# Will this change to a Trainium2 kernel pass its check?

The kernel runs 3 model parts in a row (gemma1b, dsv2, olmo1) on the 8 cores of one Trainium2 chip. It is written with Tile and Bass and kept as a source tree under src/, which a build step joins into one file. The check builds it, runs it in the instruction-level simulator with the race detector on, and compares the outputs with a reference. The source before the change passes.

## The change

~~~diff
--- a/src/common/exchange.py
+++ b/src/common/exchange.py
@@ -21,10 +21,10 @@
     phys = logical_to_physical_core_id(arm.logical - arm.logical % 8 + rank, arm.node_id_4)
     to = PhysicalAddress.from_phys(phys, node_id=arm.node_id_4)
     return to.pnc, to.rid, get_dma_mask_from_physical(int(arm) % 128, phys)
-def to_rank0(tc, every, mine):
+def to_rank0(tc, every, mine, stream):
     nc = tc.nc
     nc.sync.dma_start(every[0], mine)
-    with tc.collective(replica_groups=CHIP, shared_outs=[every[:]], sems=1, stream="rows") as cc:
+    with tc.collective(replica_groups=CHIP, shared_outs=[every[:]], sems=1, stream=stream) as cc:
         (arrived,) = cc.sems
         for arm in tc.SwitchCoreId(engines=[mybir.EngineType.Pool], n=128):
             rank = arm.logical % 8
--- a/src/common/stream.py
+++ b/src/common/stream.py
@@ -22,8 +22,8 @@
     def run(self, batches):
         for loads in batches:
             self.batch(*loads)
-def columns(tensor, source, count, dst=None):
+def pieces(tensor, source, cuts, dst=None):
     dst = tensor[:] if dst is None else dst
-    step = source.shape[2] // count
-    return [(tensor, source[:, :, at : at + step], dst[:, :, at : at + step]) for at in range(0, source.shape[2], step)]
+    edges = [0, *cuts, source.shape[1]]
+    return [(tensor, source[:, a:z, :], dst[:, a:z, :]) for a, z in zip(edges, edges[1:])]
 
--- a/src/dsv2/ffn.py
+++ b/src/dsv2/ffn.py
@@ -25,9 +25,9 @@
 def first(env, m):
     nc, b = env.nc, env.banks
     with env.lanes.section("dsv2.ffn", [m.hall2, m.gate, m.up, m.down, m.act, m.hida, m.hidb, m.parta, *b[:7]]) as s:
-        nc.gpsimd.memset(m.hida[:, 5, :], 0.0)
-        clear = s.pool.up(nc.gpsimd.memset(m.hidb[:, 5, :], 0.0))
-        nc.vector.wait_ge(s.pool.sem, clear)
+        nc.vector.memset(m.hida[:, 5, :], 0.0)
+        clear = s.dve.up(nc.vector.memset(m.hidb[:, 5, :], 0.0))
+        nc.vector.wait_ge(s.dve.sem, clear)
         ready = _lift(nc, s, m, b[0:3], TILES_ROWS, m.hida, 0, FIRST, env.stream.tick)
         nc.scalar.preload_act_table_set(LOG_EXP)
         _lower(nc, s, m, b[3:7], range(TILES), m.hida, m.parta, ready, 8 * FIRST)
--- a/src/dsv2/layer.py
+++ b/src/dsv2/layer.py
@@ -1,8 +1,8 @@
-from src.common.stream import columns
+from src.common.stream import pieces
 def rows(env, name):
     return env.ins["dsv2_" + name].rearrange("(k p) n -> p k n", p=128)
 def attention_loads(env, m):
-    return [[(w, rows(env, name))] for w, name in ((m.wkv, "w_kv"), (m.wq, "w_q"), (m.lift, "w_lift"), (m.wo, "w_o"))]
+    return {name: [(w, rows(env, name))] for w, name in ((m.wkv, "w_kv"), (m.wq, "w_q"), (m.lift, "w_lift"), (m.wo, "w_o"))}
 def pack(env, m):
     nc = env.nc
     with env.lanes.section("dsv2.pack", [m.wq, m.wkv, m.wqr, m.wkr]) as s:
@@ -12,10 +12,8 @@
         s.pool.up(nc.gpsimd.tensor_copy(m.wqr[:].rearrange("p k (h e) -> p k h e", h=2), q))
 def lift_loads(env, m):
     body = lambda t: t[:, : 16 * 684].rearrange("p (k n) -> p k n", k=16)
-    return [[(m.gate, rows(env, "w_gate"), body(m.gate))], columns(m.up, rows(env, "w_up"), 2, body(m.up))]
+    return [*pieces(m.gate, rows(env, "w_gate"), (4, 8, 12), body(m.gate)), (m.up, rows(env, "w_up"), body(m.up))]
 def lower_loads(env, m):
     down = env.ins["dsv2_w_down"]
-    body = down[:640, :].rearrange("(k p) n -> p k n", p=128)
-    parts = [*columns(m.down, body, 4, m.down[:, :5, :]), (m.down, down[640:, :], m.down[:44, 5, :])]
-    return [parts[:2], parts[2:]]
+    return [(m.down, down[:640, :].rearrange("(k p) n -> p k n", p=128), m.down[:, :5, :]), (m.down, down[640:, :], m.down[:44, 5, :])]
 
--- a/src/dsv2/output.py
+++ b/src/dsv2/output.py
@@ -7,6 +7,6 @@
     with lanes.section("dsv2.rows", [m.y1t, c.ident, m.nat, b[4], b[5]]) as s:
         leave.rows(nc, s, b[4:6], c.ident, lambda k: m.y1t[:, k, :], OWN, TILES, m.nat)
     every = nc.dram_tensor("y1_all", [8, OWN, WIDTH], BF16)
-    to_rank0(tc, every, m.nat[:OWN, :])
+    to_rank0(tc, every, m.nat[:OWN, :], "y1")
     return every, lambda: nc.sync.dma_start(out.rearrange("(j c) d -> c j d", c=8), every[:, :, :])
 
--- a/src/dsv2/plan.py
+++ b/src/dsv2/plan.py
@@ -37,12 +37,12 @@
     "hall2": (A + 3328, [128, 8, 16, 32], BF16),
     "act": (A + 34560, [128, 3, 208], F32),
     "hida": (A + 19744, [128, 6, 48], BF16),
-    "hidb": (A + 20736, [128, 6, 208], BF16),
+    "hidb": (A, [128, 6, 208], BF16),
     "parta": (A + 23232, [128, 8, 16, 6], BF16),
     "sumsa": (A + 24768, [128, 8, 16, 6], BF16),
     "partb": (A + 37920, [128, 8, 16, 26], BF16),
     "sumsb": (A + 44576, [128, 8, 16, 26], BF16),
     "y1t": (A + 51232, [128, 16, 32], BF16),
-    "nat": (A + 26304, [128, 2048], BF16),
+    "nat": (A + 37088, [128, 2048], BF16),
 }
 
--- a/src/gemma1b/layer.py
+++ b/src/gemma1b/layer.py
@@ -1,12 +1,10 @@
-from src.common.stream import columns
 from src.gemma1b.config import HIDDEN_TILES
 def rows(env, name):
     return env.ins["gemma1b_" + name].rearrange("(k p) n -> p k n", p=128)
 def attention_loads(env, m):
     return [[(w, rows(env, name))] for w, name in ((m.wk, "w_k"), (m.wv, "w_v"), (m.wq, "w_q"), (m.wo, "w_o"))]
 def lift_loads(env, m):
-    up = columns(m.up, rows(env, "w_up"), 2)
-    return [[(m.gate, rows(env, "w_gate"))], [up[0]], [up[1]]]
+    return [[(m.gate, rows(env, "w_gate"))], [(m.up, rows(env, "w_up"))]]
 def lower_loads(env, m):
     down = env.ins["gemma1b_w_down"]
     full = len(HIDDEN_TILES) - 1
--- a/src/gemma1b/output.py
+++ b/src/gemma1b/output.py
@@ -2,11 +2,12 @@
 from src.common.arena import BF16
 from src.common.exchange import to_rank0
 from src.gemma1b.config import OWN, TILES, WIDTH
-def run(env, m, out):
-    tc, nc, lanes, c, b = env.tc, env.nc, env.lanes, env.c, env.banks
-    with lanes.section("gemma.rows", [c.y0t, c.ident, m.nat, b[4], b[5]]) as s:
-        leave.rows(nc, s, b[4:6], c.ident, lambda k: c.y0t[:, k, :], OWN, TILES, m.nat)
-    every = nc.dram_tensor("y0_all", [8, OWN, WIDTH], BF16)
-    to_rank0(tc, every, m.nat[:OWN, :])
-    return lambda: nc.sync.dma_start(out.rearrange("(j c) d -> c j d", c=8), every[:, :, :])
+def rows(env, m):
+    c, b = env.c, env.banks
+    with env.lanes.section("gemma.rows", [c.y0t, c.ident, m.nat, b[4], b[5]]) as s:
+        leave.rows(env.nc, s, b[4:6], c.ident, lambda k: c.y0t[:, k, :], OWN, TILES, m.nat)
+def send(env, m, out):
+    every = env.nc.dram_tensor("y0_all", [8, OWN, WIDTH], BF16)
+    to_rank0(env.tc, every, m.nat[:OWN, :], "y0")
+    return lambda: env.nc.sync.dma_start(out.rearrange("(j c) d -> c j d", c=8), every[:, :, :])
 
--- a/src/gemma1b/plan.py
+++ b/src/gemma1b/plan.py
@@ -46,6 +46,6 @@
     "sumsb": (A + 49792, [128, 8, 9, 16], BF16),
     "fold": (A + 11520, [128, 9, 32], F32),
     "fsq": (A + 12672, [128, 9, 32], BF16),
-    "nat": (A + 47008, [128, 1152], BF16),
+    "nat": (A + 26304, [128, 1152], BF16),
 }
 
--- a/src/gemma1b/queries.py
+++ b/src/gemma1b/queries.py
@@ -9,6 +9,8 @@
         for part in range(2):
             for k in range(TILES):
                 last = nc.tensor.matmul(b[5 + part][:, :Q], m.wq[:, k, 128 * part : 128 * part + 128], m.hq[:, :, k, :], start=k == 0, stop=k == TILES - 1)
+                if part + k == 0:
+                    env.stream.tick()
             ready.append(s.pe.up(last))
         lo, hi = b[5][:, :Q], b[6][:, :Q]
         view = lambda ap: ap.rearrange("p (c t) -> p c t", c=8)
--- a/src/olmo1/layer.py
+++ b/src/olmo1/layer.py
@@ -1,11 +1,11 @@
 def loads(env, m):
     rows = lambda name: env.ins["olmo1_" + name].rearrange("(k p) n -> p k n", p=128)
     cache = lambda name: env.ins["olmo1_" + name].rearrange("b h s e -> s (b h) e")
-    wo = rows("w_o")
-    return [[load] for load in (
-        (m.k, cache("k_past")),
-        (m.wq, rows("w_q")), (m.wk, rows("w_k")), (m.wv, rows("w_v")),
-        (m.v, cache("v_past")),
-        (m.wo0, wo[:, 0:8, :]), (m.wo1, wo[:, 8:16, :]),
-    )]
+    k, wo = cache("k_past"), rows("w_o")
+    return {
+        "k0": [(m.k, k[:, :48, :], m.k[:, :48, :])], "k1": [(m.k, k[:, 48:, :], m.k[:, 48:, :])],
+        "qkv": [(m.wq, rows("w_q")), (m.wk, rows("w_k")), (m.wv, rows("w_v"))],
+        "v": [(m.v, cache("v_past"))],
+        "wo": [(m.wo0, wo[:, 0:8, :]), (m.wo1, wo[:, 8:16, :])],
+    }
 
--- a/src/schedule.py
+++ b/src/schedule.py
@@ -41,24 +41,26 @@
     o = env.arena.lay("olmo", o_plan.TABLE)
     t = setup.place(nc, env.arena)
     with tc.manual_schedule():
-        gemma_attention(env, g, t)
-        more = gemma_ffn(env, g, d)
-        dsv2_attention(env, d, g, more)
-        store0 = dsv2_out(env, d, g, o, outs)
+        gemma_attention(env, g, d, t)
+        gemma_ffn(env, g, d)
+        dsv2_attention(env, d, g)
+        dsv2_out(env, d, g, o)
         d_ffn.first(env, d)
         env.stream.gate()
-        env.stream.run(o_layer.loads(env, o)[2:])
-        y1, store1 = tail(env, d, o, outs)
+        more = o_layer.loads(env, o)
+        env.stream.batch(*more["k1"])
+        env.stream.batch(*more["qkv"])
+        store0, y1, store1 = tail(env, g, d, o, outs, more)
         o_output.clear(env, o)
         on_rank0(tc, lambda: (store0(), o_output.residual(env, o, y1), store1()))
         o_output.finish(env, o, outs[2])
-def gemma_attention(env, g, t):
-    nc, tc = env.nc, env.tc
+def gemma_attention(env, g, d, t):
+    nc, tc, stream = env.nc, env.tc, env.stream
     setup.load_first(nc, env.ins, env.c, t)
     pid = nc.sync.partition_id()
     g_entry.load(nc, env.ins, g, pid)
     setup.load_own(nc, env.ins, env.c, t, pid)
-    env.stream.run(g_layer.attention_loads(env, g))
+    stream.run(g_layer.attention_loads(env, g))
     nc.scalar.preload_act_table_set(LOG_EXP)
     with Round(tc, [g.hq[:], g.kvall[:], g.ysums[:], g.hall[:]]) as r:
         setup.fill_first(nc, env.lanes, env.arena, env.c, t)
@@ -69,27 +71,31 @@
         setup.load_rest(nc, env.ins, env.c, t)
         setup.mask(nc, env.lanes, env.c, t)
         g_queries.run(env, g)
-        env.stream.gate()
-        env.stream.run(g_layer.lift_loads(env, g))
+        stream.gate()
+        stream.run(g_layer.lift_loads(env, g))
         g_scores.run(env, g)
         g_mix.run(env, g)
         r.scatter(2, g.yhead[:])
         g_attn_out.run(env, g)
-        env.stream.gate()
-        env.stream.run(g_layer.lower_loads(env, g))
+        stream.gate()
+        more = d_layer.attention_loads(env, d)
+        stream.batch(*more["w_o"], *more["w_lift"])
         r.gather(3, g.h2[:])
         setup.fill_rest(nc, env.lanes, env.arena, env.c, t)
 def gemma_ffn(env, g, d):
+    stream = env.stream
     g_ffn.lift(env, g)
-    env.stream.gate()
-    env.stream.run(d_layer.attention_loads(env, d))
+    stream.gate()
+    stream.run(g_layer.lower_loads(env, g))
+    more = d_layer.attention_loads(env, d)
+    stream.batch(*more["w_kv"])
+    stream.batch(*more["w_q"])
     d_ffn.prepare(env, d)
-    first, *more = d_layer.lift_loads(env, d)
-    env.stream.batch(*first)
+    stream.batch(d_layer.lift_loads(env, d)[0])
     g_ffn.lower(env, g)
-    return more
-def dsv2_attention(env, d, g, more):
-    nc, tc = env.nc, env.tc
+def dsv2_attention(env, d, g):
+    nc, tc, stream = env.nc, env.tc, env.stream
+    more = d_layer.lift_loads(env, d)
     with Round(tc, [g.sumsa[:], d.hall[:], d.latall[:]]) as r:
         r.scatter(0, g.parta[:])
         d_layer.pack(env, d)
@@ -97,8 +103,8 @@
         g_ffn.lift_piece(env, g, 0, 4)
         nc.scalar.preload_act_table_set(LOG_EXP)
         g_fold.run(env, g, second=False)
-        env.stream.gate()
-        env.stream.run(more)
+        stream.gate()
+        stream.batch(*more[1:3])
         d_entry.run(env, d)
         r.gather(1, d.h[:])
         d_latent.run(env, d)
@@ -107,26 +113,25 @@
         g_ffn.lift_piece(env, g, 4, 7)
         nc.scalar.preload_act_table_set(LOG_EXP)
         d_queries.run(env, d)
-        env.stream.gate()
+        stream.gate()
+        stream.batch(*more[3:])
         d_ffn.prepare_lower(env, d)
-        env.stream.run(d_layer.lower_loads(env, d))
+        stream.batch(*d_layer.lower_loads(env, d))
         d_keys.run(env, d)
     d_scores.run(env, d)
     d_mix.run(env, d)
-def dsv2_out(env, d, g, o, outs):
+def dsv2_out(env, d, g, o):
     with Round(env.tc, [d.sums[:], d.hall2[:], g.sumsb[:]]) as r:
         r.scatter(0, d.part[:])
-        env.stream.run(o_layer.loads(env, o)[:1])
         g_ffn.lower_piece(env, g, 0, 9)
         r.scatter(2, g.partb[:])
         d_attn_out.run(env, d)
         env.stream.gate()
-        env.stream.run(o_layer.loads(env, o)[1:2])
+        env.stream.batch(*o_layer.loads(env, o)["k0"])
         r.gather(1, d.h[:])
         o_cache.run(env, o, 0, 48)
         g_fold.run(env, g, second=True)
-    return g_output.run(env, g, outs[0])
-def tail(env, d, o, outs):
+def tail(env, g, d, o, outs, more):
     nc, tc = env.nc, env.tc
     with Round(tc, [d.sumsa[:], o.hall[:], o.mixall[:], d.sumsb[:]]) as r:
         r.scatter(0, d.parta[:])
@@ -134,8 +139,12 @@
         d_ffn.lift_piece(env, d, 0, 2)
         nc.scalar.preload_act_table_set(LOG_EXP)
         d_fold.run(env, d, second=False)
+        env.stream.gate()
+        env.stream.batch(*more["v"])
+        env.stream.batch(*more["wo"])
         o_entry.run(env, o, d.y1t)
         r.gather(1, o.h[:])
+        g_output.rows(env, g)
         nc.scalar.preload_act_table_set(SILU)
         d_ffn.lift_piece(env, d, 2, 6)
         nc.scalar.preload_act_table_set(LOG_EXP)
@@ -148,5 +157,6 @@
         r.gather(2, o.mix[:])
         d_fold.run(env, d, second=True)
         o_output.project(env, o)
-    return d_output.run(env, d, outs[1])
+    store0 = g_output.send(env, g, outs[0])
+    return store0, *d_output.run(env, d, outs[1])
 
~~~

## Review

The diff gives to_rank0 a stream argument and sends gemma rows and dsv2 rows at the end of tail under the names y0 and y1 instead of the shared name rows. This look at the file of the first hunk asks which semaphores, queues and waits the collective in to_rank0 uses.

~~~text
$ cat -n src/common/exchange.py | sed -n '1,80p'
1	from concourse import mybir
2	from concourse.libnrt import get_dma_mask_from_physical, logical_to_physical_core_id, PhysicalAddress
3	CHIP = [list(range(8))]
4	class Round:
5	    def __init__(self, tc, into):
6	        self.tc, self.into = tc, into
7	    def __enter__(self):
8	        self.ctx = self.tc.collective(replica_groups=CHIP, shared_outs=self.into, sems=len(self.into))
9	        self.cc = self.ctx.__enter__()
10	        return self
11	    def __exit__(self, *exc):
12	        return self.ctx.__exit__(*exc)
13	    def _send(self, i, mine, **how):
14	        count = self.cc.remote_dma_broadcast_einops(self.into[i], mine, remote_sem=self.cc.sems[i], **how)
15	        self.cc.wait_inc(self.cc.sems[i], count, acquire=[self.into[i]])
16	    def gather(self, i, mine, pattern="R p n t -> S p R n t"):
17	        self._send(i, mine, repeat=pattern)
18	    def scatter(self, i, mine, pattern="R p S n t -> S p R n t"):
19	        self._send(i, mine, rearrange=pattern)
20	def _route(arm, rank):
21	    phys = logical_to_physical_core_id(arm.logical - arm.logical % 8 + rank, arm.node_id_4)
22	    to = PhysicalAddress.from_phys(phys, node_id=arm.node_id_4)
23	    return to.pnc, to.rid, get_dma_mask_from_physical(int(arm) % 128, phys)
24	def to_rank0(tc, every, mine):
25	    nc = tc.nc
26	    nc.sync.dma_start(every[0], mine)
27	    with tc.collective(replica_groups=CHIP, shared_outs=[every[:]], sems=1, stream="rows") as cc:
28	        (arrived,) = cc.sems
29	        for arm in tc.SwitchCoreId(engines=[mybir.EngineType.Pool], n=128):
30	            rank = arm.logical % 8
31	            if rank:
32	                pid, rid, mask = _route(arm, 0)
33	                cc.remote_dma(every[rank], mine, remote_sem=arrived, pid=pid, routing_id=rid, dma_engine_mask=mask)
34	            else:
35	                cc.wait_entry_barrier(synchronizes=[every[:]])
36	                phys = [logical_to_physical_core_id(arm.logical + r, arm.node_id_4) for r in range(8)]
37	                total = sum(get_dma_mask_from_physical(p, phys[0]).bit_count() for p in phys[1:])
38	                cc.wait_inc(arrived, total, acquire=[every[:]])
39	def on_rank0(tc, body):
40	    for arm in tc.SwitchCoreId(engines=[mybir.EngineType.SP], n=128):
41	        if arm.logical % 8 == 0:
42	            body()
~~~

Lines 24-38 show one semaphore per collective, a sync-queue copy of every[0], remote sends on Pool, and an entry-barrier wait at line 35 on rank 0. They do not show what stream selects. This look, from the keyword stream at line 27, asks where the library defines the stream of a collective and its semaphore.

~~~text
$ grep -rnE 'stream\b|entry_barrier|exit_barrier' lib/concourse
(library or docs, not printed)
~~~

The result pointed to lib/concourse/bass.py lines 1300-1302, 1456 and 1724-1768, where barrier semaphores are keyed by replica groups and stream, but the list was cut before the collective itself. This look, from the same keyword, asks where the documented rule for two collectives with different streams stands.

~~~text
$ grep -rnE 'def collective|SETS_IN_TURN|same stream|other stream|different streams?|distinct streams?|stream=|barrier_monotonic|wait_entry_barrier' lib/concourse
(library or docs, not printed)
~~~

The result pointed to lib/concourse/kernels/custom_comms/mesh.py line 103 and integration.py line 7160 for stream rules, yet it did not show the Tile collective's own rule, so that question stays open. The diff moves hidb and nat in src/dsv2/plan.py. This look asks which dsv2 tiles lie on bytes A to A+2496 and A+37088 to A+41184.

~~~text
$ cat -n src/dsv2/plan.py | sed -n '1,49p'
1	from src.common.arena import BF16, F32, WEIGHT as W, WORK as A
2	TABLE = {
3	    "wkv": (W + 69312, [128, 16, 576], BF16),
4	    "wq": (W + 87744, [128, 16, 384], BF16),
5	    "wqr": (W + 100032, [128, 16, 128], BF16),
6	    "lift": (W + 104128, [128, 4, 512], BF16),
7	    "wo": (W + 108224, [128, 2, 2048], BF16),
8	    "gate": (W + 116416, [128, 11040], BF16),
9	    "up": (W, [128, 11040], BF16),
10	    "down": (W + 22080, [128, 6, 2048], BF16),
11	    "wkr": (A + 25152, [128, 16, 128], BF16),
12	    "hall": (W + 138496, [128, 8, 16, 32], BF16),
13	    "xg": (A + 13280, [128, 16, 32], F32),
14	    "sq": (A + 15328, [128, 16, 32], BF16),
15	    "lv": (A + 13280, [128, 4, 256], BF16),
16	    "h": (A + 16352, [128, 16, 32], BF16),
17	    "rs": (A + 17376, [128, 32], F32),
18	    "lat": (A + 17504, [128, 5, 32], BF16),
19	    "latg": (A + 17824, [128, 4, 32], F32),
20	    "lsq": (A + 18336, [128, 4, 32], BF16),
21	    "lrs": (A + 18592, [128, 32], F32),
22	    "mix": (A + 18720, [128, 2, 256], BF16),
23	    "latall": (A + 29920, [128, 8, 5, 32], BF16),
24	    "q": (A + 32480, [128, 3, 256], BF16),
25	    "kn": (A + 34016, [128, 2, 256], BF16),
26	    "kr": (A + 35040, [128, 2, 256], BF16),
27	    "v": (A + 36064, [128, 2, 256], BF16),
28	    "t": (A + 47008, [128, 2, 256], F32),
29	    "sm": (W + 146688, [128, 4, 256], F32),
30	    "st": (A + 53888, [128, 16], F32),
31	    "p": (W + 138496, [128, 4, 256], F32),
32	    "pn": (W + 142592, [128, 4, 256], BF16),
33	    "pt": (W + 144640, [128, 2, 2, 256], BF16),
34	    "part": (A + 37088, [128, 8, 16, 32], BF16),
35	    "sums": (A + 22848, [128, 8, 16, 32], BF16),
36	    "x1": (A + 32480, [128, 16, 32], F32),
37	    "hall2": (A + 3328, [128, 8, 16, 32], BF16),
38	    "act": (A + 34560, [128, 3, 208], F32),
39	    "hida": (A + 19744, [128, 6, 48], BF16),
40	    "hidb": (A + 20736, [128, 6, 208], BF16),
41	    "parta": (A + 23232, [128, 8, 16, 6], BF16),
42	    "sumsa": (A + 24768, [128, 8, 16, 6], BF16),
43	    "partb": (A + 37920, [128, 8, 16, 26], BF16),
44	    "sumsb": (A + 44576, [128, 8, 16, 26], BF16),
45	    "y1t": (A + 51232, [128, 16, 32], BF16),
46	    "nat": (A + 26304, [128, 2048], BF16),
47	}
~~~

The listing holds the old addresses, hidb at A+20736 and nat at A+26304; at the diff's addresses hidb lies below hall2 (line 37, A+3328) and nat overlaps part (line 34, A+37088) and partb (line 43, A+37920). This look, following that table's WORK import, asks which olmo tiles lie on bytes A to A+2496 and on the old and new nat ranges.

~~~text
$ grep -rnE '^ +"\w+": .*\[128|WORK = |WORK as' src/olmo1/plan.py
1:from src.common.arena import BF16, F32, WEIGHT as W, WORK as A
3:    "k": (W + 71232, [128, 96, 128], BF16),
4:    "v": (W + 46656, [128, 96, 128], BF16),
5:    "wq": (W + 95808, [128, 16, 256], BF16),
6:    "wk": (W + 104000, [128, 16, 256], BF16),
7:    "wv": (W + 138496, [128, 16, 256], BF16),
8:    "wo0": (W + 112192, [128, 8, 256], BF16),
9:    "wo1": (W + 146688, [128, 8, 256], BF16),
10:    "mean": (A + 11520, [128, 6], F32),
11:    "cen": (A + 11552, [128, 16, 6], F32),
12:    "cg": (A + 11936, [128, 16, 6], F32),
13:    "sq": (A + 12320, [128, 16, 6], BF16),
14:    "rs": (A + 12512, [128, 8], F32),
15:    "h": (A + 12544, [128, 16, 6], BF16),
16:    "hall": (A + 13280, [128, 8, 16, 6], BF16),
17:    "qk": (A + 14816, [128, 192], BF16),
18:    "turned": (A + 15200, [128, 192], F32),
19:    "qr": (A + 15968, [128, 192], BF16),
20:    "vt": (A + 16352, [128, 96], F32),
21:    "prod": (A + 16736, [128, 96], F32),
22:    "s": (A + 17120, [128, 96], F32),
23:    "st": (A + 17504, [128, 16], F32),
24:    "p": (A + 17568, [128, 128], F32),
25:    "pn": (A + 18080, [128, 128], BF16),
26:    "pt": (A + 18336, [128, 96], BF16),
27:    "new": (A + 18528, [128, 128], F32),
28:    "t": (A + 19040, [128, 96], F32),
29:    "mix": (A + 19424, [128, 2, 48], BF16),
30:    "mixall": (A + 52256, [128, 8, 2, 48], BF16),
31:    "y": (A + 11520, [128, 256], BF16),
32:    "x": (A + 30400, [128, 2048], BF16),
33:    "yall": (A + 3328, [128, 8, 256], BF16),
34:    "out": (A + 7424, [128, 2048], BF16),
~~~

The olmo table shows yall from A+3328 and x at A+30400 to A+34496, so neither covers A to A+2496, nor the two nat ranges at A+26304 and A+37088. The diff also moves gemma nat and delays gemma.rows into tail. This look asks which gemma tiles lie on those bytes.

~~~text
$ cat -n src/gemma1b/plan.py | sed -n '1,52p'
1	from src.common.arena import BF16, F32, WEIGHT as W, WORK as A
2	TABLE = {
3	    "wk": (W, [128, 9, 256], BF16),
4	    "wv": (W + 4608, [128, 9, 256], BF16),
5	    "wq": (W + 9216, [128, 9, 256], BF16),
6	    "wo": (W + 13824, [128, 2, 1152], BF16),
7	    "gate": (W + 22080, [128, 9, 864], BF16),
8	    "up": (W + 37632, [128, 9, 864], BF16),
9	    "down": (W + 53184, [128, 7, 1152], BF16),
10	    "xo": (A, [128, 1152], BF16),
11	    "xt": (A + 2304, [128, 9, 48], F32),
12	    "sq": (A + 4032, [128, 9, 48], BF16),
13	    "xg": (A + 4896, [128, 9, 48], F32),
14	    "rs": (A + 49600, [128, 48], F32),
15	    "kprod": (A + 6624, [128, 4, 48], F32),
16	    "ksq": (A + 7392, [128, 2, 48], BF16),
17	    "krs": (A + 7584, [128, 48], F32),
18	    "kvo": (A + 7776, [128, 4, 48], BF16),
19	    "kvall": (A + 8160, [128, 8, 4, 48], BF16),
20	    "hmine": (A + 11232, [128, 8, 9, 24], BF16),
21	    "hq": (A + 39712, [128, 8, 9, 24], BF16),
22	    "vt": (A + 47008, [128, 2, 384], BF16),
23	    "v": (A + 43168, [128, 3, 256], BF16),
24	    "qprod": (A + 15168, [128, 4, 192], F32),
25	    "qsq": (A + 18240, [128, 2, 192], BF16),
26	    "qrs": (A + 19008, [128, 192], F32),
27	    "qt": (A + 19776, [128, 2, 192], BF16),
28	    "sm": (A + 20544, [128, 2, 384], F32),
29	    "p": (A + 23616, [128, 2, 384], F32),
30	    "pn": (A + 26688, [128, 2, 384], BF16),
31	    "pt": (A + 28224, [128, 3, 192], BF16),
32	    "st": (A + 29376, [128, 16], F32),
33	    "mix": (A + 29440, [128, 2, 192], BF16),
34	    "yhead": (A + 15168, [128, 8, 9, 24], BF16),
35	    "ysums": (A + 49792, [128, 8, 9, 24], BF16),
36	    "t": (A + 30208, [128, 9, 48], F32),
37	    "h2": (A + 31936, [128, 9, 48], BF16),
38	    "x1": (A + 45280, [128, 9, 48], F32),
39	    "hall": (A + 32800, [128, 8, 9, 48], BF16),
40	    "act": (A, [128, 3, 256], F32),
41	    "hida": (A + 3072, [128, 7, 256], BF16),
42	    "hidb": (A + 52096, [128, 7, 128], BF16),
43	    "parta": (A + 6912, [128, 8, 9, 32], BF16),
44	    "partb": (A, [128, 8, 9, 16], BF16),
45	    "sumsa": (A + 20544, [128, 8, 9, 32], BF16),
46	    "sumsb": (A + 49792, [128, 8, 9, 16], BF16),
47	    "fold": (A + 11520, [128, 9, 32], F32),
48	    "fsq": (A + 12672, [128, 9, 32], BF16),
49	    "nat": (A + 47008, [128, 1152], BF16),
50	}
~~~

gemma partb, the source of scatter(2), covers A to A+2304, so hidb at A to A+2496 now overlaps it, and DVE clears A+2080 onward. Hazards so far: hidb over partb, dsv2 nat over partb, gemma nat kept longer, load counts, separate streams. This look, from lanes.section and arena.lay, asks what orders overlapping tiles.

~~~text
$ grep -rnE 'class (Arena|Lane|Lanes|Section|Stream)|def (section|lay|place|__enter__|__exit__|up|gate|tick|batch)|tile\(|alias|overlap|release|acquire|tc\.|critical' src/common
src/common/arena.py:5:class Arena:
src/common/arena.py:12:    def lay(self, prefix, table):
src/common/stream.py:1:class Stream:
src/common/stream.py:5:        self.sems = [tc.alloc_semaphore(f"stream{i}") for i in range(self.DEPTH)]
src/common/stream.py:6:        self.pace, self.ticks, self.need = tc.alloc_semaphore("pace"), 0, 0
src/common/stream.py:7:    def tick(self):
src/common/stream.py:8:        self.tc.nc.tensor.nop().then_inc(self.pace, 1)
src/common/stream.py:10:    def gate(self):
src/common/stream.py:12:    def batch(self, *loads):
src/common/stream.py:15:        with self.tc.tile_critical(name=f"load{self.turn}", done={(sem, 16 * len(loads)): [t[:] for t in tensors]}):
src/common/stream.py:17:                self.tc.nc.sync.wait_ge(self.pace, self.need)
src/common/stream.py:20:                self.tc.nc.sync.dma_start(dst[0] if dst else tensor[:], source).then_inc(sem, 16)
src/common/order.py:5:    def up(self, ins):
src/common/order.py:9:class Section:
src/common/order.py:14:    def __enter__(self):
src/common/order.py:16:        self.ctx = self.tc.tile_critical(name=self.name, done=self.done)
src/common/order.py:22:    def __exit__(self, *exc):
src/common/order.py:29:class Lanes:
src/common/order.py:33:        self.sets = [{e: tc.alloc_semaphore(f"lane_{e}{i}") for e in ENGINES} for i in range(self.RING)]
src/common/order.py:34:    def section(self, name, uses):
src/common/setup.py:20:def place(nc, arena):
src/common/env.py:7:        self.tc, self.nc, self.ins = tc, tc.nc, ins
src/common/env.py:8:        self.arena = Arena(tc.nc, stack)
src/common/exchange.py:7:    def __enter__(self):
src/common/exchange.py:8:        self.ctx = self.tc.collective(replica_groups=CHIP, shared_outs=self.into, sems=len(self.into))
src/common/exchange.py:11:    def __exit__(self, *exc):
src/common/exchange.py:15:        self.cc.wait_inc(self.cc.sems[i], count, acquire=[self.into[i]])
src/common/exchange.py:25:    nc = tc.nc
src/common/exchange.py:27:    with tc.collective(replica_groups=CHIP, shared_outs=[every[:]], sems=1, stream="rows") as cc:
src/common/exchange.py:29:        for arm in tc.SwitchCoreId(engines=[mybir.EngineType.Pool], n=128):
src/common/exchange.py:38:                cc.wait_inc(arrived, total, acquire=[every[:]])
src/common/exchange.py:40:    for arm in tc.SwitchCoreId(engines=[mybir.EngineType.SP], n=128):
~~~

The result shows both loads and sections run as tile_critical blocks with done entries of a semaphore and its tiles, on rings of semaphores; it did not show what orders overlapping tiles. This look, from Stream.batch and gate at lines 10-20, asks how batches reuse a semaphore and what count gate and tick make the sync queue await.

~~~text
$ cat -n src/common/stream.py | sed -n '1,30p'
1	class Stream:
2	    DEPTH = 8
3	    def __init__(self, tc):
4	        self.tc, self.turn = tc, 0
5	        self.sems = [tc.alloc_semaphore(f"stream{i}") for i in range(self.DEPTH)]
6	        self.pace, self.ticks, self.need = tc.alloc_semaphore("pace"), 0, 0
7	    def tick(self):
8	        self.tc.nc.tensor.nop().then_inc(self.pace, 1)
9	        self.ticks += 1
10	    def gate(self):
11	        self.need = self.ticks
12	    def batch(self, *loads):
13	        sem = self.sems[self.turn % self.DEPTH]
14	        tensors = list({id(load[0]): load[0] for load in loads}.values())
15	        with self.tc.tile_critical(name=f"load{self.turn}", done={(sem, 16 * len(loads)): [t[:] for t in tensors]}):
16	            if self.need:
17	                self.tc.nc.sync.wait_ge(self.pace, self.need)
18	                self.need = 0
19	            for tensor, source, *dst in loads:
20	                self.tc.nc.sync.dma_start(dst[0] if dst else tensor[:], source).then_inc(sem, 16)
21	        self.turn += 1
22	    def run(self, batches):
23	        for loads in batches:
24	            self.batch(*loads)
25	def columns(tensor, source, count, dst=None):
26	    dst = tensor[:] if dst is None else dst
27	    step = source.shape[2] // count
28	    return [(tensor, source[:, :, at : at + step], dst[:, :, at : at + step]) for at in range(0, source.shape[2], step)]
~~~

Lines 8-20 show pace is raised from tick and awaited on nc.sync at the count in gate; each load has its done count of 16 per copy. They did not show how a reused ring semaphore is reset. This look, from tile_critical in src/common/order.py, asks how a section declares tiles and rewinds its semaphores.

~~~text
$ cat -n src/common/order.py | sed -n '1,50p'
1	ENGINES = ("pe", "act", "dve", "pool")
2	class Line:
3	    def __init__(self, sem):
4	        self.sem, self.n = sem, 0
5	    def up(self, ins):
6	        ins.then_inc(self.sem, 1)
7	        self.n += 1
8	        return self.n
9	class Section:
10	    def __init__(self, tc, name, sems, uses):
11	        self.tc, self.name, self.uses, self.done = tc, name, list(uses), {}
12	        self.lines = {e: Line(sems[e]) for e in ENGINES}
13	        self.early = set()
14	    def __enter__(self):
15	        self.pe, self.act, self.dve, self.pool = (self.lines[e] for e in ENGINES)
16	        self.ctx = self.tc.tile_critical(name=self.name, done=self.done)
17	        self.ctx.__enter__()
18	        return self
19	    def free(self, line, count, *tensors):
20	        self.done.setdefault((line.sem, count), []).extend(t[:] for t in tensors)
21	        self.early |= {id(t) for t in tensors}
22	    def __exit__(self, *exc):
23	        if exc[0] is None:
24	            last = [t[:] for t in self.uses if id(t) not in self.early]
25	            for line in self.lines.values():
26	                if line.n:
27	                    self.done.setdefault((line.sem, line.n), []).extend(last)
28	        return self.ctx.__exit__(*exc)
29	class Lanes:
30	    RING = 4
31	    def __init__(self, tc):
32	        self.tc, self.turn = tc, 0
33	        self.sets = [{e: tc.alloc_semaphore(f"lane_{e}{i}") for e in ENGINES} for i in range(self.RING)]
34	    def section(self, name, uses):
35	        sems = self.sets[self.turn % self.RING]
36	        self.turn += 1
37	        return Section(self.tc, name, sems, uses)
~~~

Section lines 14-28 hand Tile the done counts per tile and hold no wait for earlier users; Lanes cycles four semaphore sets, and no reset shows, so that stays with Tile. This look, from tc.collective and its stream keyword, asks what docs promise on stream order and tile_critical waits.

~~~text
$ grep -rnE 'stream=|one stream|same stream|entry.barrier|wait_entry_barrier|local_sem|shared_outs|tile_critical.*(wait|order|semaphore)|done=\{?' docs
(library or docs, not printed)
~~~

The docs pointed to docs/trainium-docs/programming-models/02-tile.md lines 118-160: section bodies are raw, and with done= the values count from the entry and the ordering is divided between Tile and the kernel; stream order was not shown and stays open. The diff loads w_o and w_lift, W+104128 to W+116416, before setup.fill_rest. This look asks where setup.place puts its tiles.

~~~text
$ cat -n src/common/setup.py | sed -n '1,80p'
1	import numpy as np
2	from concourse import bass, mybir
3	from src.common.arena import BF16, F32, WEIGHT, half
4	from src.common.consts import ALU, EPS, FAR, GAINS, LATER, ROWS
5	from src.common import tables
6	I32 = mybir.dt.int32
7	AT = WEIGHT + 138496
8	TEMPS = {
9	    "grow": (AT, [128, 128], BF16),
10	    "key1": (AT + 256, [128, 8, 48], I32),
11	    "late": (AT + 8448, [128, 2, 384], F32),
12	    "own": (AT + 3328, [128, 2, 128], BF16),
13	    "query": (AT + 7424, [128, 2, 2, 128], BF16),
14	    "turns": (AT + 3840, [128, 256], F32),
15	    "grow2": (AT + 4864, [128, 128], BF16),
16	    "key2": (AT + 5120, [128, 8, 32], I32),
17	    "cs2": (AT + 6144, [128, 2, 2, 32], BF16),
18	    "cs2r": (AT + 6400, [128, 2, 2, 4, 32], BF16),
19	}
20	def place(nc, arena):
21	    t = arena.lay("setup", TEMPS)
22	    t.tables = nc.inline_tensor(np.concatenate([tables.identity(), tables.quarter_turn(32), tables.quarter_turn(64)], axis=1), "tables32")
23	    t.where = nc.inline_tensor(tables.positions(), "positions32")
24	    return t
25	def load_first(nc, ins, c, t):
26	    nc.scalar.dma_start(c.ident32[:], t.tables[:, 0:128])
27	    for name, (first, rows, _, _) in GAINS.items():
28	        if first < LATER:
29	            nc.scalar.dma_start(t.grow[first : first + rows, :], ins[name].rearrange("(r d) -> r d", d=128))
30	def load_own(nc, ins, c, t, pid):
31	    for i, name in enumerate(("cos", "sin")):
32	        mine = ins["gemma1b_" + name].rearrange("(j c) d -> c j d", c=8)[bass.ds(pid, 1), :, :]
33	        nc.sync.dma_start(t.own[:48, i, :], mine.rearrange("o j d -> (o j) d"))
34	        tiles = ins["gemma1b_" + name].rearrange("(s k p) d -> s p k d", s=2, p=96)
35	        nc.sync.dma_start(t.query[:96, i, :, :], tiles[bass.ds(pid % 2, 1), :, :, :].rearrange("o p k d -> (o p) k d"))
36	    nc.sync.dma_start(c.pos[:, 2:6], t.where[:, bass.ds(pid * 4 + 2, 4)])
37	def load_rest(nc, ins, c, t):
38	    nc.gpsimd.iota(t.key1[:], [[1, 8], [8, 48]], base=0, channel_multiplier=0)
39	    nc.gpsimd.dma_start(t.turns[:], t.tables[:, 128:384])
40	    nc.gpsimd.dma_start(c.pos[:, 0:2], t.where[:, 0:2])
41	    for name, (first, rows, _, _) in GAINS.items():
42	        if first >= LATER:
43	            at = first - LATER
44	            nc.gpsimd.dma_start(t.grow2[at : at + rows, :], ins[name].rearrange("(r d) -> r d", d=128))
45	    for row, name in ((92, "olmo1_cos"), (93, "olmo1_sin")):
46	        for at in (0, 64):
47	            nc.gpsimd.dma_start(t.grow2[row - LATER : row - LATER + 1, at : at + 64], ins[name][:, :])
48	    for i, name in enumerate(("cos", "sin")):
49	        tiles = ins["dsv2_" + name].rearrange("(j q c) d -> c j q d", q=2, c=4)
50	        for k in range(4):
51	            nc.gpsimd.dma_start(t.cs2[32 * k : 32 * k + 32, i, :, :], tiles[k, :, :, :])
52	def gains(nc, dve, c, got, first, last):
53	    for at, count, added, factor in [*GAINS.values(), (92, 2, 0.0, 1.0)]:
54	        if first <= at < last:
55	            dve.up(nc.vector.tensor_scalar(c.gain[:, at : at + count], got[:, at - first : at - first + count], added, factor, ALU.add, ALU.mult))
56	def fill_first(nc, lanes, arena, c, t):
57	    b = arena.banks
58	    uses = [c.eps, c.ident, c.ones, c.ident32, c.gain, c.cos1, c.sin1, c.cosq, c.sinq, t.grow, t.own, t.query, b[0], b[2]]
59	    with lanes.section("setup", uses) as s:
60	        pe, act, dve = s.pe, s.act, s.dve
61	        nc.vector.memset(c.ones[:], 1.0)
62	        for i, value in enumerate(EPS):
63	            nc.vector.memset(c.eps[:, i : i + 1], value)
64	        ident = dve.up(nc.vector.tensor_copy(c.ident[:], c.ident32[:]))
65	        nc.tensor.wait_ge(dve.sem, ident)
66	        rows = pe.up(nc.tensor.transpose(half(b[0])[:, 0:LATER], t.grow[:LATER, :], c.ident[:LATER, :LATER]))
67	        for i in range(2):
68	            last = nc.tensor.transpose(half(b[2])[:, 64 * i : 64 * i + 48], t.own[:48, i, :], c.ident[:48, :48])
69	            for k in range(2):
70	                at = 128 + 192 * i + 96 * k
71	                last = nc.tensor.transpose(half(b[2])[:, at : at + 96], t.query[:96, i, k, :], c.ident[:96, :96])
72	        own = pe.up(last)
73	        nc.scalar.wait_ge(pe.sem, own)
74	        nc.scalar.copy(c.cos1[:], half(b[2])[:, 0:48])
75	        nc.scalar.copy(c.sin1[:], half(b[2])[:, 64:112])
76	        nc.scalar.copy(c.cosq[:], half(b[2])[:, 128:320])
77	        act.up(nc.scalar.copy(c.sinq[:], half(b[2])[:, 320:512]))
78	        nc.vector.wait_ge(pe.sem, rows)
79	        gains(nc, dve, c, half(b[0]), 0, LATER)
80	def mask(nc, lanes, c, t):
~~~

Setup temporaries start at WEIGHT + 138496 (line 7), above W+116416 where wo ends, so that earlier load misses fill_rest's data. The diff adds one DVE increment ahead of _lift in first. This look at the hunk's file asks whether _lift and _lower wait on fixed DVE counts, and who zeroes and reads hidb.

~~~text
$ cat -n src/dsv2/ffn.py | sed -n '1,70p'
1	from src.common import ffn
2	from src.common.consts import ACT, LOG_EXP
3	from src.dsv2.config import FIRST, HIDDEN_ROWS, OWN, TILES
4	TILES_ROWS = list(enumerate(HIDDEN_ROWS))
5	def prepare(env, m):
6	    for t in (m.gate, m.up):
7	        env.nc.gpsimd.memset(t[:, 16 * 684 :], 0.0)
8	def prepare_lower(env, m):
9	    env.nc.gpsimd.memset(m.down[:, 5, :], 0.0)
10	def _lift(nc, s, m, banks, tiles, hid, a, z, tick=None):
11	    return ffn.lift(
12	        nc, s, banks, tiles, TILES,
13	        lambda i, k: m.gate[:, 684 * k + 128 * i : 684 * k + 128 * i + 128],
14	        lambda i, k: m.up[:, 684 * k + 128 * i : 684 * k + 128 * i + 128],
15	        lambda k: m.hall2[:, :, k, a:z],
16	        ACT.Silu, lambda i: m.act[:, i, :], lambda i: hid[: HIDDEN_ROWS[i], i, :], 8 * (z - a), tick,
17	    )
18	def _lower(nc, s, m, banks, outs, hid, part, ready, columns):
19	    ffn.lower(
20	        nc, s, banks, outs, 6,
21	        lambda n, k: m.down[:, k, 128 * n : 128 * n + 128],
22	        lambda k: hid[:, k, :], ready,
23	        lambda n: part[:, :, n, :], columns, lambda bank: bank.rearrange("p (c t) -> p c t", c=8),
24	    )
25	def first(env, m):
26	    nc, b = env.nc, env.banks
27	    with env.lanes.section("dsv2.ffn", [m.hall2, m.gate, m.up, m.down, m.act, m.hida, m.hidb, m.parta, *b[:7]]) as s:
28	        nc.gpsimd.memset(m.hida[:, 5, :], 0.0)
29	        clear = s.pool.up(nc.gpsimd.memset(m.hidb[:, 5, :], 0.0))
30	        nc.vector.wait_ge(s.pool.sem, clear)
31	        ready = _lift(nc, s, m, b[0:3], TILES_ROWS, m.hida, 0, FIRST, env.stream.tick)
32	        nc.scalar.preload_act_table_set(LOG_EXP)
33	        _lower(nc, s, m, b[3:7], range(TILES), m.hida, m.parta, ready, 8 * FIRST)
34	def lift_piece(env, m, first, last):
35	    nc, b = env.nc, env.banks
36	    with env.lanes.section("dsv2.lift", [m.hall2, m.gate, m.up, m.act, m.hidb, *b[5 : 5 + min(3, last - first)]]) as s:
37	        _lift(nc, s, m, b[5:8], TILES_ROWS[first:last], m.hidb, FIRST, OWN)
38	def lower_piece(env, m, first, last):
39	    nc, b = env.nc, env.banks
40	    with env.lanes.section("dsv2.lower", [m.hidb, m.down, m.partb, *b[5 : 5 + min(3, last - first)]]) as s:
41	        _lower(nc, s, m, b[5:8], range(first, last), m.hidb, m.partb, (), 8 * (OWN - FIRST))
~~~

src/dsv2/ffn.py lines 25-41 show DVE waits for the clear, lift_piece writes hidb and lower_piece reads it; the waits inside common ffn.lift are not shown, so a fixed DVE count stays open, as do stream rules and the end of sends. Does the changed kernel pass the check with those points open?

## Verdict

1. The change moves hidb and both nat tiles, clears hidb on DVE, regroups weight loads, delays gemma.rows, and sends y0 and y1 one after the other at the end of tail on separate streams.
2. hidb (A to A+2496) overlaps gemma partb (A to A+2304), the scatter source. Section declares hidb (ffn.py:27, order.py:22-28), so Tile likely orders the clear after that send; the lines on a send's end were not read. This point is open, but small.
3. dsv2 nat (A+37088 to A+41184) overlaps partb (from A+37920). The same rule decides; the two are likely ordered, but this is open. It misses olmo x, which ends at A+34496.
4. Gemma nat (A+26304 to A+28608) lies after dsv2 sumsa's end at A+26304 and before x at A+30400; dsv2 sums and wkr overlap, likely finished before. The shared tiles' addresses were not read.
5. The earlier w_o and w_lift end at W+116416, below setup temporaries at WEIGHT+138496 (setup.py:7): closed. Done counts follow the number of copies (stream.py:15-20). Reset of the eight reused semaphores was not read.
6. The clear adds one DVE increment. Line.up returns the running count (order.py:5-8); a fixed count in common ffn.lift would break, unread, open.
7. The weightiest risk is the two consecutive to_rank0 collectives (exchange.py:24-38). Both traverse Pool in one order, y0 then y1, with separate DRAM tensors; separate stream keys likely separate barrier semaphores. No cycle is visible. Likely passes.

Forecast: passes.

## The check

~~~text
tile_stack_gemma1b_dsv2_olmo1.py: 49 modules, 1504 lines
Relative error of output 0 in the simulator: 5.047e-03
Relative error of output 1 in the simulator: 6.667e-03
Relative error of output 2 in the simulator: 7.557e-03
1 passed
~~~

## What the pass rests on

The kernel passes with errors of 5.047e-03, 6.667e-03 and 7.557e-03; the result does not say which choice carries that. The diff moves gemma nat from A+47008 to A+26304, and dsv2 sumsb spans A+44576 to A+51232. This look at tail asks when rows and send run relative to the scatter into sumsb.

~~~text
$ cat -n src/schedule.py | sed -n '120,163p'
120	        d_keys.run(env, d)
121	    d_scores.run(env, d)
122	    d_mix.run(env, d)
123	def dsv2_out(env, d, g, o):
124	    with Round(env.tc, [d.sums[:], d.hall2[:], g.sumsb[:]]) as r:
125	        r.scatter(0, d.part[:])
126	        g_ffn.lower_piece(env, g, 0, 9)
127	        r.scatter(2, g.partb[:])
128	        d_attn_out.run(env, d)
129	        env.stream.gate()
130	        env.stream.batch(*o_layer.loads(env, o)["k0"])
131	        r.gather(1, d.h[:])
132	        o_cache.run(env, o, 0, 48)
133	        g_fold.run(env, g, second=True)
134	def tail(env, g, d, o, outs, more):
135	    nc, tc = env.nc, env.tc
136	    with Round(tc, [d.sumsa[:], o.hall[:], o.mixall[:], d.sumsb[:]]) as r:
137	        r.scatter(0, d.parta[:])
138	        nc.scalar.preload_act_table_set(SILU)
139	        d_ffn.lift_piece(env, d, 0, 2)
140	        nc.scalar.preload_act_table_set(LOG_EXP)
141	        d_fold.run(env, d, second=False)
142	        env.stream.gate()
143	        env.stream.batch(*more["v"])
144	        env.stream.batch(*more["wo"])
145	        o_entry.run(env, o, d.y1t)
146	        r.gather(1, o.h[:])
147	        g_output.rows(env, g)
148	        nc.scalar.preload_act_table_set(SILU)
149	        d_ffn.lift_piece(env, d, 2, 6)
150	        nc.scalar.preload_act_table_set(LOG_EXP)
151	        o_token.run(env, o)
152	        o_cache.run(env, o, 48, 96)
153	        d_ffn.lower_piece(env, d, 0, 16)
154	        r.scatter(3, d.partb[:])
155	        o_scores.run(env, o)
156	        o_mix.run(env, o)
157	        r.gather(2, o.mix[:])
158	        d_fold.run(env, d, second=True)
159	        o_output.project(env, o)
160	    store0 = g_output.send(env, g, outs[0])
161	    return store0, *d_output.run(env, d, outs[1])
~~~

Lines 136-160 show gemma.rows inside the Round whose shared_outs include d.sumsb, scatter(3) after it, and send only at line 160, so the rows stay live across those arrivals. This look, from shared_outs, asks where the collective's rule on local accesses to a shared output during the block is written.

~~~text
$ grep -rnE 'shared_outs|def wait_inc|def collective|stream:' lib/concourse/tile.py
(library or docs, not printed)
~~~

The result pointed to lib/concourse/tile.py, with wait_inc at line 727. This look there asks what a write between the entry of a collective and the wait_inc on a shared output does, for a tile that overlaps that output's bytes.

~~~text
$ cat -n lib/concourse/tile.py | sed -n '660,739p'
(library or docs, not printed)
~~~

The class docstring of the collective stands around line 660 of lib/concourse/tile.py; wait_inc, defined at line 727 there, continues past line 739. This look at the following lines asks which later accesses wait for the arrivals named in acquire, and on what condition.

~~~text
$ cat -n lib/concourse/tile.py | sed -n '740,800p'
(library or docs, not printed)
~~~

The lines show that, for a buffer named in acquire, what this core reads or writes there after the wait_inc is ordered behind the arrivals; they did not show a check of a write made between entry and arrival through an overlapping tile. This trial returns gemma nat to A+47008, inside dsv2 sumsb, and asks whether the new address is what keeps gemma's output rows intact.

The new address of gemma nat, A+26304, keeps the rows out of dsv2 sumsb, A+44576 to A+51232. The change writes nat at src/schedule.py:147, inside the Round whose shared_outs name d.sumsb (line 136), and sends it at line 160. At the old A+47008 the arrivals from scatter(3) land on the gemma rows with no order against the local writes of nat, so the kernel should fail with a data race, or with a bad read when send takes the overwritten rows.

~~~diff
--- a/src/gemma1b/plan.py
+++ b/src/gemma1b/plan.py
@@ -46,6 +46,6 @@
     "sumsb": (A + 49792, [128, 8, 9, 16], BF16),
     "fold": (A + 11520, [128, 9, 32], F32),
     "fsq": (A + 12672, [128, 9, 32], BF16),
-    "nat": (A + 26304, [128, 1152], BF16),
+    "nat": (A + 47008, [128, 1152], BF16),
 }
 
~~~

The build likely succeeds. The run likely stops with a RaceCondition between a peer's write of dsv2 sumsb and gemma.rows' write of nat; less likely, a conflicting-bytes read of nat or sumsb comes first.

~~~text
tile_stack_gemma1b_dsv2_olmo1.py: 49 modules, 1504 lines
E   concourse.bass_interp.WorkerRaceCondition: Worker process crashed during simulation: 1 (exit code 1), 2 (exit code 1), 4 (exit code 1), 6 (exit code 1), 8 (exit code 1)
E   Worker 1 raised bass_rust.RaceCondition: Multi-core race on timed_kernel/dsv2_sumsb_200: prior op issued by core 0, current op issued by core 5 (detected on core 0)
E   WRITE(timed_kernel/dsv2_sumsb_200) without proper synchronization with prior op WRITE(timed_kernel/gemma_nat_158) which is core 0 DVE instruction #177, but this WRITE is only synchronized with core 0 DVE instructions through #176.
E   Prior Instruction I-2468 : DVE TensorCopy wait:S[lane_pe1]>=53 out=[dt.bfloat16@timed_kernel/gemma_nat_158_set+1024:[[1152, 48], [1, 128]]] in=[dt.bfloat16@bank5_set:[[1024, 48], [1, 128]]]  update:S[lane_dve1]++1 layer=timed_kernel
E   Current Instruction I-2956 :  PL RemoteDMABroadcastHostgenTriggerAnt wait:S[lane_pe0]>=42 out=[dt.bfloat16@timed_kernel/dsv2_sumsb_200_set:[[3328, 128], [1, 3328]]] in=[dt.bfloat16@timed_kernel/dsv2_partb_199_set:[[3328, 128], [1, 3328]]] contiguous_bytes=832 remote_sem=131 remote_sem_name=collective_5_88 local_sem_update=SyncUpdate(sync_type='semaphore', id=134, ant_name='DMAHOSTGEN0_88', update_mode='sem-add-imm', update_value=16, update_reg=None) src_stride_d=832 src_stride_i=262144 src_stride_j=0 dst_stride_s=832 dst_stride_i=262144 dst_stride_j=0 dim_i=128 dim_j=1 dst_shared=False cce=0 cce_dtype=0 replica_group_size=8 port_peer_only=False  layer=timed_kernel
E   Prior WRITE AP: PhysicalAccessPattern(ap=[[1152, 48], [1, 128]], offset=1024, dtype=dt.bfloat16, dynamic_ap_info=None, memref='timed_kernel/gemma_nat_158', memsetref='timed_kernel/gemma_nat_158_set', shape_register=None, bass_ap=None)
E   Current WRITE AP: PhysicalAccessPattern(ap=[[3328, 128], [1, 416]], offset=2080, dtype=dt.bfloat16, dynamic_ap_info=None, memref='timed_kernel/dsv2_sumsb_200', memsetref='timed_kernel/dsv2_sumsb_200_set', shape_register=None, bass_ap=None)
E   Shadow view of prior WRITE:1664
E   Shadow view of current WRITE:2355
E   Prior Instruction Traceback:
E     File "test_sim_stack_gemma1b_dsv2_olmo1.py", line 1161, in test_tile_stack_gemma1b_dsv2_olmo1
E       _rtest()
E     File "test_sim_stack_gemma1b_dsv2_olmo1.py", line 867, in test_tile_stack_gemma1b_dsv2_olmo1
E       _ret = tile_stack_gemma1b_dsv2_olmo1_kernel(tc, ins, outs)
E     File "src/main.py:17, in tile_stack_gemma1b_dsv2_olmo1_kernel
E       schedule__run(tc, {name: ap for name, ap in ins.items()}, outs, stack)
E     File "src/schedule.py:53, in schedule__run
E       store0, y1, store1 = schedule__tail(env, g, d, o, outs, more)
E     File "src/schedule.py:147, in schedule__tail
E       gemma1b_output__rows(env, g)
E     File "src/gemma1b/output.py:8, in gemma1b_output__rows
E       common_leave__rows(env.nc, s, b[4:6], c.ident, lambda k: c.y0t[:, k, :], gemma1b_config__OWN, gemma1b_config__TILES, m.nat)
E     File "src/common/leave.py:14, in common_leave__rows
E       dve.up(nc.vector.tensor_copy(dst, got))
E   Current Instruction Traceback:
E     File "test_sim_stack_gemma1b_dsv2_olmo1.py", line 1161, in test_tile_stack_gemma1b_dsv2_olmo1
E       _rtest()
E     File "test_sim_stack_gemma1b_dsv2_olmo1.py", line 867, in test_tile_stack_gemma1b_dsv2_olmo1
E       _ret = tile_stack_gemma1b_dsv2_olmo1_kernel(tc, ins, outs)
E     File "src/main.py:17, in tile_stack_gemma1b_dsv2_olmo1_kernel
E       schedule__run(tc, {name: ap for name, ap in ins.items()}, outs, stack)
E     File "src/schedule.py:53, in schedule__run
E       store0, y1, store1 = schedule__tail(env, g, d, o, outs, more)
E     File "src/schedule.py:154, in schedule__tail
E       r.scatter(3, d.partb[:])
E     File "src/common/exchange.py:19, in scatter
E       self._send(i, mine, rearrange=pattern)
E     File "src/common/exchange.py:14, in _send
E       count = self.cc.remote_dma_broadcast_einops(self.into[i], mine, remote_sem=self.cc.sems[i], **how)
E     File "concourse/tile.py", line 989, in remote_dma_broadcast_einops
E     File "concourse/bass.py", line 830, in remote_dma_broadcast_einops
E   (The other workers' errors are in this exception's `raised`, and on stderr.)
1 failed
~~~

## Why

In src/schedule.py the changed tail writes gemma nat at line 147, inside the Round whose shared_outs hold d.sumsb (line 136), and sends it at line 160. In src/gemma1b/plan.py nat now takes A+26304 to A+28608, clear of dsv2 sumsb at A+44576 to A+51232, and this version passed. With only that address put back to A+47008, the run stopped with a RaceCondition: core 5's scatter(3) write of dsv2_sumsb was not ordered after core 0's DVE write of gemma_nat. The runs do not isolate hidb, dsv2 nat, the load grouping or the streams.

To carry away: here, gemma nat written on sumsb's bytes inside the Round raced with a peer's scatter, while writing and sending it from those bytes before that Round opened, or writing it inside the Round on other bytes, held.

Read before the verdict: src/common/exchange.py:1-80, src/dsv2/plan.py:1-49, src/gemma1b/plan.py:1-52, src/common/stream.py:1-30, src/common/order.py:1-50, src/common/setup.py:1-80, src/dsv2/ffn.py:1-70.
